# Will this change to a Trainium2 kernel pass its check?

The kernel runs 3 model parts in a row (nomic, lumina, bloom560) on the 8 cores of one Trainium2 chip. It is written with Tile and Bass and kept as a source tree under src/, which a build step joins into one file. The check builds it, runs it in the instruction-level simulator with the race detector on, and compares the outputs with a reference. The source before the change passes.

## The change

~~~diff
--- a/src/common/attention.py
+++ b/src/common/attention.py
@@ -26,7 +26,7 @@
         self.neg = None if self.single else arena.tile(tag + "_neg", [P, 2, nk // chunk, 4], F32)
         self.low = arena.tile(tag + "_low", [P, 2, 4], BF)
         self.maxima, self.ready, self.twinned = {}, {}, {}
-        self.twins_free = None
+        self.twins_free = {}
         self.free = {}
         self.n_score = self.n_st = 0
         self.stored = {}
@@ -61,7 +61,7 @@
         half = self.chunk // 2
         q, k = (x[64:128, :] for x in b.twin)
         src = b.k[0:64, :].rearrange("p (c h n) -> p c h n", h=2, n=half)[:, :, 1]
-        self.pipe.wait("vector", self.twins_free)
+        self.pipe.wait("vector", self.twins_free.get(id(b.q)) or self.twins_free.get(None))
         self.nc.vector.tensor_copy(q, b.q[0:64, :])
         last = self.nc.vector.tensor_copy(k.rearrange("p (c n) -> p c n", n=half), src)
         self.twinned[id(b.twin)] = self.pipe.mark("vector", last)
@@ -96,7 +96,7 @@
     def step(self, i, b, t, tiles):
         nc, pipe, (slot, done) = self.nc, self.pipe, self.waiting.pop(0)
         mix, prob = self.mix[i % 2], self.prob[i % 2]
-        pipe.wait("scalar", done, self.free.get(("prob", i % 2)) if t == 0 else None)
+        pipe.wait("scalar", done, self.free.get(("prob", i % 2)) if t == 0 else None, self.free.pop(("prob", i % 2, t), None))
         made = pipe.mark("scalar", nc.scalar.activation(prob[t][:, : b.w], self.st[slot][:, : b.w], ACT.Exp, scale=self.scale))
         self.free["st", slot] = made
         def add():
@@ -138,6 +138,7 @@
             if blocks[i].twin and all(b.twin is not blocks[i].twin for b in blocks[1:i]):
                 plan.insert(max(0, len(plan) - len(units) - 2), (plan[max(0, len(plan) - len(units) - 2)][0], lambda b=blocks[i]: self.make_twin(b)))
         def take(g):
+            nonlocal plan
             while plan and plan[0][0] <= g:
                 plan.pop(0)[1]()
         self.rows(0, blocks[0])
@@ -148,7 +149,7 @@
         for step in steps[:2]:
             self.scores_t(*step)
         if late:
-            late()
+            plan = sorted(plan + late(), key=lambda entry: entry[0])
         take(-1)
         for g, (i, b, t) in enumerate(steps):
             add = self.step(i, b, t, tiles)
--- a/src/lumina/qkv.py
+++ b/src/lumina/qkv.py
@@ -112,14 +112,18 @@
         for unit, warm in zip(maxima[2:], (2, 5)):
             unit()
             att.keep_warm(warm)
+        att.twins_free[id(self.q[2])] = self.marks["v", TOKENS // P - 2]
         def late():
             self.apply(n - 1)
+            att.free["mix", 0] = att.free["inv", 0] = att.free["inv", 1] = self.marks["normed", n - 1]
             self.rotate(n - 1)
+            for t in (3, 5, 7):
+                att.free["prob", 0, t] = self.marks["turned", n - 1]
+            att.free["prob", 1] = self.marks["turned", n - 1]
+            return [(2, place)]
+        def place():
             self.place(n - 1, True)
-            for i in range(2):
-                att.free["prob", i], att.free["inv", i] = self.marks["turned", n - 1], self.marks["normed", n - 1]
-            att.free["mix", 0], att.free["mix", 1] = self.marks["normed", n - 1], self.marks["home1", n - 1]
-            att.twins_free = self.marks["home1", n - 1]
+            att.free["mix", 1] = att.twins_free[None] = self.marks["home1", n - 1]
         return late
     def tiles(self):
         return (
~~~

## Review

The diff rewrites the guards that late() in src/lumina/qkv.py leaves for the attention, and splits out a place() that runs from the plan. This read of the file's lines asks which tiles rotate and apply write, and what each mark stands for.

~~~text
$ cat -n src/lumina/qkv.py | sed -n '1,75p'
1	from src.common import project
2	from src.common.kinds import ACT, ALU, BF, P
3	from src.lumina.config import BLOCK, COLS, HALF_CHUNKS, HEADS, TOKENS
4	from src.lumina.fold import V
5	TILES = ((2, "qk"), (1, "k"), (0, "q"))
6	class Heads:
7	    def __init__(self, nc, arena, consts):
8	        self.nc, self.consts = nc, consts
9	        self.v = arena.tile("l_v", [P, TOKENS // P, HEADS, 128], BF)
10	        for h in range(HEADS):
11	            nc.gpsimd.memset(self.v[:, :, h, 0:64] if h == 1 else self.v[:, :, h, 64:128], 1.0)
12	        self.q, self.k = ([arena.tile(f"l_{key}{h}", [P, TOKENS], BF) for h in range(HEADS)] for key in "qk")
13	        for tile in self.q + self.k:
14	            nc.gpsimd.memset(tile[64:128, :], 0.0)
15	        for tile in self.k:
16	            nc.gpsimd.memset(tile[64:65, :], 1.0)
17	        self.eps = arena.eps[1e-6]
18	        self.homes = {"k": self.k[0:2], "q": self.q[0:2], "qk": (self.q[2], self.k[2])}
19	        self.units = [(at, gain, b) for at, gain in TILES for b in range(2)]
20	        self.marks = {}
21	    def take(self, x, fold, tables):
22	        self.x, self.wf, self.bias, self.bv = x, fold.out, fold.bias, fold.bv
23	        self.tables, self.mats, self.turns = tables.base.tables, tables.mats, tables.tile
24	    def at(self, what, u):
25	        return self.marks.get((what, u))
26	    def project(self, u):
27	        at, _, b = self.units[u]
28	        self.pipe.wait("tensor", self.at("normed", u - 3))
29	        out = self.ps[u % 3].rearrange("p (r n) -> p r n", n=BLOCK)
30	        for c in range(HALF_CHUNKS):
31	            last = self.nc.tensor.matmul(out, self.wf[:, c, 128 * at : 128 * at + 128], self.x[:, 4 * b : 4 * b + 4, c, :],
32	                                         start=c == 0, stop=c == HALF_CHUNKS - 1)
33	        self.pipe.wait("scalar", self.pipe.mark("tensor", last), self.at("ms", u - 2))
34	        one = self.nc.scalar.activation(self.sq[u % 2], self.ps[u % 3], ACT.Square, bias=self.bias[:, at : at + 1])
35	        self.marks["sq", u] = self.pipe.mark("scalar", one)
36	    def values(self, t0):
37	        nc, pipe, v = self.nc, self.pipe, self.v
38	        pipe.wait("tensor", self.at("v", t0 - 2))
39	        for t in range(2):
40	            pairs = [(self.x[:, t0 + t, c, :], self.wf[:, c, V]) for c in range(HALF_CHUNKS)]
41	            last = project.accumulate(nc, self.pv[:, t, :], pairs + [(self.consts.ones_b[0:1, :], self.bv[0:1, :])])
42	        pipe.wait("scalar", pipe.mark("tensor", last))
43	        parts = self.pv.rearrange("p t (h e) -> p t h e", e=64)
44	        nc.scalar.copy(v[:, t0 : t0 + 2, 0:3:2, 0:64], parts[:, :, 0:3:2, :])
45	        self.marks["v", t0] = pipe.mark("scalar", nc.scalar.copy(v[:, t0 : t0 + 2, 1, 64:128], parts[:, :, 1, :]))
46	    def norm(self, u):
47	        nc, pipe, i = self.nc, self.pipe, u % 2
48	        pipe.wait("tensor", self.marks["sq", u], self.at("ln", u - 2))
49	        self.marks["ms", u] = pipe.mark("tensor", nc.tensor.matmul(self.ms[i], self.consts.head_mean, self.sq[i], start=True, stop=True))
50	        pipe.wait("scalar", self.marks["ms", u], self.at("normed", u - 2))
51	        self.marks["ln", u] = pipe.mark("scalar", nc.scalar.activation(self.rms[i], self.ms[i], ACT.Ln, bias=self.eps))
52	        pipe.wait("scalar", self.marks["ln", u])
53	        self.marks["rms", u] = pipe.mark("scalar", nc.scalar.activation(self.rms[i], self.rms[i], ACT.Exp, scale=-0.5))
54	    def apply(self, u):
55	        nc, pipe, i = self.nc, self.pipe, u % 2
56	        pipe.wait("vector", self.marks["rms", u])
57	        at = self.units[u][0]
58	        one = nc.vector.scalar_tensor_tensor(self.nrm[i], self.ps[u % 3], self.bias[:, at : at + 1], self.rms[i], ALU.add, ALU.mult)
59	        self.marks["normed", u] = pipe.mark("vector", one)
60	    def rotate(self, u):
61	        nc, pipe, i = self.nc, self.pipe, u % 2
62	        _, gain, b = self.units[u]
63	        span = slice(512 * b, 512 * b + 512)
64	        pipe.wait("vector", self.marks["normed", u], self.at("turned", u - 2))
65	        for to, table in zip((self.a[i], self.b[i]), self.tables):
66	            one = nc.vector.tensor_tensor(to, self.nrm[i], table[:, span], ALU.mult)
67	        free = [self.at("home0", u - 2), self.at("home1", u - 2)] if u < len(self.units) - 1 else self.marks["v", TOKENS // P - 2]
68	        pipe.wait("tensor", pipe.mark("vector", one), free)
69	        nc.tensor.matmul(self.turn[u], self.mats[gain][0], self.a[i], start=True, stop=False)
70	        one = nc.tensor.matmul(self.turn[u], self.mats[gain][1], self.b[i], start=False, stop=True)
71	        self.marks["turned", u] = pipe.mark("tensor", one)
72	    def place(self, u, alone=False):
73	        nc, pipe = self.nc, self.pipe
74	        _, gain, b = self.units[u]
75	        span = slice(512 * b, 512 * b + 512)
~~~

The diff's second half of src/lumina/qkv.py changes late() near line 112. This read asks what place does with its True argument, which queue or engine the home1 mark stands for, and which tiles are handed to the attention.

~~~text
$ cat -n src/lumina/qkv.py | sed -n '76,150p'
76	        both = ("scalar", nc.scalar.copy), ("scalar", nc.scalar.copy) if alone else ("vector", nc.vector.tensor_copy)
77	        for h, (engine, copy) in enumerate(both):
78	            pipe.wait(engine, self.marks["turned", u])
79	            one = copy(self.homes[gain][h][0:64, span], self.turn[u][64 * h : 64 * h + 64])
80	            self.marks[f"home{h}", u] = pipe.mark(engine, one)
81	    def run(self, att, maxima):
82	        n, self.pipe = len(self.units), att.pipe
83	        self.sq, self.nrm, self.a, self.b = (att.prob[0][2 * i : 2 * i + 2] for i in range(4))
84	        self.rms = [tile[:] for tile in att.inv]
85	        self.ms = [att.score[0][:, 512 * i : 512 * i + 512] for i in range(2)]
86	        self.turn = [att.st[u % 2][:] for u in range(n - 1)] + [att.mix[1][:]]
87	        self.ps = [att.score[1][:, 0:512], att.score[1][:, 512:1024], att.mix[0][:]]
88	        self.pv = att.mix[1][:, : 2 * COLS].rearrange("p (t n) -> p t n", t=2)
89	        att.n_score = 1
90	        for s in range(n):
91	            if s >= 3:
92	                self.place(s - 3)
93	            if s >= 1:
94	                self.norm(s - 1)
95	            self.project(s)
96	            if s >= 2:
97	                self.rotate(s - 2)
98	                self.values(2 * (s - 2))
99	            if s >= 1:
100	                self.apply(s - 1)
101	        self.rotate(n - 2)
102	        att.free["score", 1] = self.marks["normed", n - 2]
103	        maxima[0]()
104	        self.norm(n - 1)
105	        att.free["score", 0], att.free["mix", 1] = self.marks["ln", n - 1], self.marks["v", TOKENS // P - 2]
106	        att.keep_warm(3)
107	        maxima[1]()
108	        att.keep_warm(1)
109	        for u in (n - 3, n - 2):
110	            self.place(u, True)
111	            att.free["st", u % 2] = self.marks["home1", u]
112	        for unit, warm in zip(maxima[2:], (2, 5)):
113	            unit()
114	            att.keep_warm(warm)
115	        def late():
116	            self.apply(n - 1)
117	            self.rotate(n - 1)
118	            self.place(n - 1, True)
119	            for i in range(2):
120	                att.free["prob", i], att.free["inv", i] = self.marks["turned", n - 1], self.marks["normed", n - 1]
121	            att.free["mix", 0], att.free["mix", 1] = self.marks["normed", n - 1], self.marks["home1", n - 1]
122	            att.twins_free = self.marks["home1", n - 1]
123	        return late
124	    def tiles(self):
125	        return (
126	            [(t, ("tensor", "vector", "scalar")) for t in [*self.q, *self.k, self.x, self.wf]]
127	            + [(t, ("vector",)) for t in self.tables] + [(t, ("tensor",)) for t in (self.turns, self.bv, self.consts.ones_b)]
128	            + [(self.v, ("tensor", "scalar")), (self.bias, ("scalar", "vector")), (self.consts.eps, ("scalar",))]
129	        )
~~~

The diff changes make_twin and the wait of the exponential in src/common/attention.py. This read asks how the mix, prob and inv tiles are allocated, and which writers consult the free table.

~~~text
$ cat -n src/common/attention.py | sed -n '1,80p'
1	from typing import Any, Callable, NamedTuple
2	from src.common.kinds import ACT, ALU, AX, BF, EXP_SET, F32, P
3	class Block(NamedTuple):
4	    q: Any
5	    k: Any
6	    v: Callable
7	    q0: int
8	    w: int
9	    top: bool
10	    store: Callable
11	    home: Any = None
12	    twin: Any = None
13	def halves(top):
14	    low, high = slice(0, 64), slice(64, 128)
15	    return (low, high) if top else (high, low)
16	class Attention:
17	    def __init__(self, arena, pipe, consts, tag, nk, chunk, scale, prob1=None):
18	        self.nc, self.pipe, self.consts, self.nk, self.chunk, self.scale = arena.nc, pipe, consts, nk, chunk, scale
19	        self.score = [arena.bank(f"score{i}", [P, 1024]) for i in range(2)]
20	        self.st = [arena.bank(f"st{i}", [P, 512]) for i in range(2)]
21	        self.mix = [arena.bank(f"mix{i}", [P, 512]) for i in range(2)]
22	        self.probs = [arena.tile(f"{tag}_prob{i}", [P, nk // P, 512], BF) for i in range(1 if prob1 else 2)]
23	        self.prob = [[tile[:, t, :] for t in range(nk // P)] for tile in self.probs] + ([prob1] if prob1 else [])
24	        self.inv = [arena.tile(f"{tag}_inv{i}", [P, 512], F32) for i in range(2)]
25	        self.single = nk == chunk
26	        self.neg = None if self.single else arena.tile(tag + "_neg", [P, 2, nk // chunk, 4], F32)
27	        self.low = arena.tile(tag + "_low", [P, 2, 4], BF)
28	        self.maxima, self.ready, self.twinned = {}, {}, {}
29	        self.twins_free = None
30	        self.free = {}
31	        self.n_score = self.n_st = 0
32	        self.stored = {}
33	    def tiles(self):
34	        all3 = ("tensor", "vector", "scalar")
35	        out = [(t, all3) for t in self.score] + [(t, ("tensor", "vector", "scalar")) for t in self.probs]
36	        out += [(t, all3) for t in self.st]
37	        out += [(t, all3) for t in self.mix] + [(t, ("vector", "scalar")) for t in self.inv]
38	        out += [] if self.single else [(self.neg, ("vector",))]
39	        return out + [(self.low, ("tensor", "vector")), (self.consts.low, ("tensor",))]
40	    def score_units(self, i, b):
41	        def unit(t, c):
42	            slot = self.n_score % 2
43	            self.n_score += 1
44	            ps = self.score[slot]
45	            self.pipe.wait("tensor", self.free.get(("score", slot)))
46	            rows, half = slice(b.q0 + t * P, b.q0 + (t + 1) * P), self.chunk // 2
47	            both = ps[:].rearrange("p (h n) -> p h n", h=2)[:, :, :half]
48	            split = b.twin and i > 0
49	            if split:
50	                self.pipe.wait("tensor", self.twinned[id(b.twin)])
51	            for h in range(2):
52	                part, k0 = slice(64 * h, 64 * h + 64) if split else slice(0, P), c * self.chunk + h * half
53	                q, k = (b.twin[0], b.twin[1][part, c * half : (c + 1) * half]) if split and h else (b.q, b.k[part, k0 : k0 + half])
54	                last = self.nc.tensor.matmul(both[:, h], q[part, rows], k, start=True, stop=True)
55	            self.pipe.wait("vector", self.pipe.mark("tensor", last), self.free.get(("low", i % 2)) if self.single else None)
56	            out = self.low[:, i % 2, t : t + 1] if self.single else self.neg[:, i % 2, c, t : t + 1]
57	            best = self.nc.vector.reduce_max(out, both, AX.XY, negate=True)
58	            self.free["score", slot] = self.maxima[i] = self.pipe.mark("vector", best)
59	        return [lambda t=t, c=c: unit(t, c) for c in range(self.nk // self.chunk) for t in range(b.w // P)]
60	    def make_twin(self, b):
61	        half = self.chunk // 2
62	        q, k = (x[64:128, :] for x in b.twin)
63	        src = b.k[0:64, :].rearrange("p (c h n) -> p c h n", h=2, n=half)[:, :, 1]
64	        self.pipe.wait("vector", self.twins_free)
65	        self.nc.vector.tensor_copy(q, b.q[0:64, :])
66	        last = self.nc.vector.tensor_copy(k.rearrange("p (c n) -> p c n", n=half), src)
67	        self.twinned[id(b.twin)] = self.pipe.mark("vector", last)
68	    def rows(self, i, b):
69	        nc, pipe, n, slot = self.nc, self.pipe, b.w // P, self.n_score % 2
70	        self.n_score, self.turned_at, ps = self.n_score + 1, slot, self.score[slot]
71	        low, made = self.low[:, i % 2, :n], self.maxima[i]
72	        if not self.single:
73	            neg = self.neg[:, i % 2]
74	            pipe.wait("vector", made, self.free.get(("low", i % 2)))
75	            made = pipe.mark("vector", nc.vector.tensor_tensor(low, neg[:, 0, :n], neg[:, 1, :n], ALU.min))
76	        pipe.wait("tensor", made, self.free.get(("score", slot)))
77	        for t in range(n):
78	            last = nc.tensor.matmul(ps[64:65, t * P : (t + 1) * P], low[:, t : t + 1], self.consts.ident, start=True, stop=True)
79	        self.turned = self.free["low", i % 2] = pipe.mark("tensor", last)
80	    def copy_rows(self, i, b):
~~~

The diff makes plan nonlocal in take and merges the list returned by late() into it. This read asks in which order the plan entries, late, make_twin and the steps are issued.

~~~text
$ cat -n src/common/attention.py | sed -n '81,160p'
81	        nc, pipe = self.nc, self.pipe
82	        engine, copy = ("vector", nc.vector.tensor_copy) if self.single and i else ("scalar", nc.scalar.copy)
83	        pipe.wait(engine, self.turned)
84	        made = pipe.mark(engine, copy(b.q[64:65, b.q0 : b.q0 + b.w], self.score[self.turned_at][64:65, : b.w]))
85	        self.ready[i] = self.free["score", self.turned_at] = made
86	    def next_st(self):
87	        slot = self.n_st % 2
88	        self.n_st += 1
89	        self.pipe.wait("tensor", self.free.get(("st", slot)))
90	        return slot, self.st[slot]
91	    def scores_t(self, i, b, t):
92	        slot, ps = self.next_st()
93	        self.pipe.wait("tensor", self.ready[i])
94	        one = self.nc.tensor.matmul(ps[:, : b.w], b.k[:, t * P : (t + 1) * P], b.q[:, b.q0 : b.q0 + b.w], start=True, stop=True)
95	        self.waiting.append((slot, self.pipe.mark("tensor", one)))
96	    def step(self, i, b, t, tiles):
97	        nc, pipe, (slot, done) = self.nc, self.pipe, self.waiting.pop(0)
98	        mix, prob = self.mix[i % 2], self.prob[i % 2]
99	        pipe.wait("scalar", done, self.free.get(("prob", i % 2)) if t == 0 else None)
100	        made = pipe.mark("scalar", nc.scalar.activation(prob[t][:, : b.w], self.st[slot][:, : b.w], ACT.Exp, scale=self.scale))
101	        self.free["st", slot] = made
102	        def add():
103	            pipe.wait("tensor", made, self.free.get(("mix", i % 2)) if t == 0 else None)
104	            last = nc.tensor.matmul(mix[:, : b.w], b.v(t), prob[t][:, : b.w], start=t == 0, stop=t == tiles - 1)
105	            if t == tiles - 1:
106	                self.free["prob", i % 2] = pipe.mark("tensor", last)
107	        return add
108	    def end(self, i, b, part):
109	        nc, pipe, (good, sums) = self.nc, self.pipe, halves(b.top)
110	        mix, inv = self.mix[i % 2], self.inv[i % 2]
111	        if part == 0:
112	            pipe.wait("scalar", self.free["prob", i % 2], self.free.get(("inv", i % 2)))
113	            self.inverted = pipe.mark("scalar", nc.scalar.activation(inv[good, : b.w], mix[sums, : b.w], ACT.Ln))
114	        elif part == 1:
115	            pipe.wait("scalar", self.inverted)
116	            self.inverted = pipe.mark("scalar", nc.scalar.activation(inv[good, : b.w], inv[good, : b.w], ACT.Exp, scale=-1.0))
117	        else:
118	            pipe.wait("vector", self.inverted)
119	            last = pipe.mark("vector", b.store(nc.vector, mix[good, : b.w], inv[good, : b.w]))
120	            self.free["mix", i % 2] = self.free["inv", i % 2] = last
121	            self.stored[id(b.home)] = (b.home, last)
122	    def begin(self, warm=0):
123	        self.nc.scalar.preload_act_table_set(EXP_SET)
124	        self.keep_warm(warm)
125	    def keep_warm(self, n):
126	        self.pipe.wait("tensor", self.free.get(("mix", 1)))
127	        for _ in range(n):
128	            self.nc.tensor.matmul(self.mix[1][:], self.consts.ident, self.consts.low[:].rearrange("p m n -> p (m n)"), start=True, stop=True)
129	    def run(self, blocks, late=None):
130	        tiles, self.waiting = self.nk // P, []
131	        early, lead = (5, 2) if self.single else (4, 3)
132	        turn_at = lambda i: tiles - early if i else tiles - 3
133	        plan = []
134	        for i in range(1, len(blocks)):
135	            units, last = self.score_units(i, blocks[i]), turn_at(i - 1) - lead
136	            first = tiles if i > 1 else last + 3
137	            plan += [(tiles * (i - 1) + last - (len(units) - 1 - n) * first // len(units), unit) for n, unit in enumerate(units)]
138	            if blocks[i].twin and all(b.twin is not blocks[i].twin for b in blocks[1:i]):
139	                plan.insert(max(0, len(plan) - len(units) - 2), (plan[max(0, len(plan) - len(units) - 2)][0], lambda b=blocks[i]: self.make_twin(b)))
140	        def take(g):
141	            while plan and plan[0][0] <= g:
142	                plan.pop(0)[1]()
143	        self.rows(0, blocks[0])
144	        take(-2)
145	        self.keep_warm(2 if late else 0)
146	        self.copy_rows(0, blocks[0])
147	        steps = [(i, b, t) for i, b in enumerate(blocks) for t in range(tiles)]
148	        for step in steps[:2]:
149	            self.scores_t(*step)
150	        if late:
151	            late()
152	        take(-1)
153	        for g, (i, b, t) in enumerate(steps):
154	            add = self.step(i, b, t, tiles)
155	            if t == turn_at(i) + 1 and i + 1 < len(blocks):
156	                self.copy_rows(i + 1, blocks[i + 1])
157	            if i and t in (0, 2, 3):
158	                self.end(i - 1, blocks[i - 1], (0, 2, 3).index(t))
159	            if t in (1, 3):
160	                take(g)
~~~

By the diff, late() now leaves place(n - 1) in the plan at key 2. Hazards: q0/q1 read before place, the twin guard's id key and memory, prob[0] slices, prob[1]'s memory, mix[1] without its free mark, and plan order. Which lines follow take in the step loop of src/common/attention.py?

~~~text
$ cat -n src/common/attention.py | sed -n '159,200p'
159	            if t in (1, 3):
160	                take(g)
161	            if g + 2 < len(steps):
162	                self.scores_t(*steps[g + 2])
163	            add()
164	            take(g)
165	            if t == turn_at(i) and i + 1 < len(blocks):
166	                self.rows(i + 1, blocks[i + 1])
167	        for part in range(3):
168	            self.end(i, b, part)
169	def bufs(make, tag, nk, chunk, first, last, probs=2):
170	    out = [make(f"{tag}_prob{i}", nk // P * 1024, first, last) for i in range(probs)]
171	    out += [make(f"{tag}_inv{i}", 2048, first, last) for i in range(2)]
172	    out += [] if nk == chunk else [make(tag + "_neg", 8 * (nk // chunk) * 4, first, last)]
173	    return out + [make(tag + "_low", 16, first, last)]
~~~

The diff keys twins_free by id(b.q), and line 23 of src/common/attention.py accepts prob1 from outside. This search asks who builds the blocks, twins and prob1, and whether the key id(self.q[2]) can match.

~~~text
$ grep -rnE 'twin|prob1|Block\(|Attention\(|late|att\.free|\.maxima|score_units' src
src/bloom560/inputs.py:65:            project.accumulate(self.nc, ps[:, i : i + 1], ((self.wqkv[:, i, c, :], self.shifts[:, 0, c : c + 1]) for c in range(CHUNKS)))
src/bloom560/inputs.py:73:            project.accumulate(self.nc, ps[:, j : j + 1], ((self.up[:, c, cols], self.shifts[:, 1, c : c + 1]) for c in range(CHUNKS)))
src/bloom560/mlp.py:10:        project.accumulate(nc, ps[:, d, :], ((ahead.wo[r][:, cols], mix[:, r, :]) for r in range(CHUNKS)))
src/bloom560/mlp.py:30:        project.accumulate(nc, ps[:, j, :], ((ahead.up[:, c, cols], gained[:, c, :]) for c in range(CHUNKS)))
src/bloom560/mlp.py:38:        project.accumulate(nc, ps[:, d, :], ((ahead.down[:, j, cols], hid[:, j, :]) for j in range(HID_TILES)))
src/bloom560/attend.py:15:        project.accumulate(nc, ps[:, i, :], ((ahead.wqkv[:, i, c, :], gained[:, c, :]) for c in range(CHUNKS)))
src/bloom560/attend.py:29:        project.accumulate(nc, pv[:], ((h[:, c, :], ahead.wqkv[:, 2, c, :]) for c in range(CHUNKS)))
src/banks.py:5:    "xt": Banks(0, 1, 4), "xt_late": Banks(0, 1, 2), "tab": Banks(6, 1, 2), "qk": Banks(2, 1, 2), "turn": Banks(4, 1, 2), "vec": Banks(6, 1, 1), "mod": Banks(7, 1, 1),
src/common/project.py:1:def accumulate(nc, ps, pairs):
src/common/attention.py:3:class Block(NamedTuple):
src/common/attention.py:12:    twin: Any = None
src/common/attention.py:17:    def __init__(self, arena, pipe, consts, tag, nk, chunk, scale, prob1=None):
src/common/attention.py:22:        self.probs = [arena.tile(f"{tag}_prob{i}", [P, nk // P, 512], BF) for i in range(1 if prob1 else 2)]
src/common/attention.py:23:        self.prob = [[tile[:, t, :] for t in range(nk // P)] for tile in self.probs] + ([prob1] if prob1 else [])
src/common/attention.py:28:        self.maxima, self.ready, self.twinned = {}, {}, {}
src/common/attention.py:29:        self.twins_free = None
src/common/attention.py:40:    def score_units(self, i, b):
src/common/attention.py:48:            split = b.twin and i > 0
src/common/attention.py:50:                self.pipe.wait("tensor", self.twinned[id(b.twin)])
src/common/attention.py:53:                q, k = (b.twin[0], b.twin[1][part, c * half : (c + 1) * half]) if split and h else (b.q, b.k[part, k0 : k0 + half])
src/common/attention.py:58:            self.free["score", slot] = self.maxima[i] = self.pipe.mark("vector", best)
src/common/attention.py:60:    def make_twin(self, b):
src/common/attention.py:62:        q, k = (x[64:128, :] for x in b.twin)
src/common/attention.py:64:        self.pipe.wait("vector", self.twins_free)
src/common/attention.py:67:        self.twinned[id(b.twin)] = self.pipe.mark("vector", last)
src/common/attention.py:71:        low, made = self.low[:, i % 2, :n], self.maxima[i]
src/common/attention.py:129:    def run(self, blocks, late=None):
src/common/attention.py:135:            units, last = self.score_units(i, blocks[i]), turn_at(i - 1) - lead
src/common/attention.py:138:            if blocks[i].twin and all(b.twin is not blocks[i].twin for b in blocks[1:i]):
src/common/attention.py:139:                plan.insert(max(0, len(plan) - len(units) - 2), (plan[max(0, len(plan) - len(units) - 2)][0], lambda b=blocks[i]: self.make_twin(b)))
src/common/attention.py:145:        self.keep_warm(2 if late else 0)
src/common/attention.py:150:        if late:
src/common/attention.py:151:            late()
src/nomic/attend.py:26:    att = Attention(arena, pipe, consts, "n", TOKENS, KEY_CHUNK, SCALE)
src/nomic/attend.py:27:    own = [Block(q[0], k[0], lambda t: v[:, t, 0, :], q0, w, True, _own_store(send[0], q0, w), send[0]) for q0, w in QUERY_BLOCKS]
src/nomic/attend.py:28:    both = [Block(q[1], k[1], lambda t: v[:, t, 1, :], q0, w, False, _shared_store(send[1], q0, consts.mask), send[1])
src/nomic/attend.py:35:        for unit in att.score_units(0, blocks[0]):
src/nomic/qkv.py:26:        project.accumulate(nc, ps[:], ((self.sel[which][:, c, :], self.xt[:, c, n0 : n0 + w]) for c in range(CHUNKS)))
src/nomic/qkv.py:52:            pipe.wait("tensor", att.free.get(("mix", slot)))
src/nomic/qkv.py:55:                last = project.accumulate(nc, ps[:, t, :], ((self.xt[:, c, tok], self.sel[2][:, c, :]) for c in range(CHUNKS)))
(61 lines in all)
~~~

Line 23 takes prob1 from outside, but the 40 lines stopped before src/lumina, so the builder is not shown. The diff's late() lies in src/lumina. Which blocks, twins and prob1 does src/lumina/attend.py, the counterpart of the printed src/nomic/attend.py, build?

~~~text
$ cat -n src/lumina/attend.py | sed -n '1,70p'
1	from src.common import exchange
2	from src.common.attention import Attention, Block, halves
3	from src.common.kinds import ALU, BF, P
4	from src.lumina.config import BLOCK, HEADS, QUERY_BLOCKS, SCALE, TOKENS
5	WARM = 14
6	def _store(send, top, q0, w):
7	    good, _ = halves(top)
8	    out = send[good, q0 // BLOCK : (q0 + w) // BLOCK, :]
9	    cut = lambda x: x.rearrange("p (s n) -> p s n", n=BLOCK)
10	    return lambda vector, mix, inv: vector.tensor_tensor(out, cut(mix), cut(inv), ALU.mult)
11	def attend(nc, tc, arena, pipe, consts, heads):
12	    q, k, v = heads.q, heads.k, heads.v
13	    send = [arena.tile(f"l_send{h}", [P if h == 1 else 64, 8, BLOCK], BF) for h in range(HEADS)]
14	    flat = heads.x[:].rearrange("p r c n -> p (r c n)")
15	    att = Attention(arena, pipe, consts, "l", TOKENS, TOKENS, SCALE, [flat[:, 512 * t : 512 * t + 512] for t in range(TOKENS // P)])
16	    kt = arena.tile("l_kt", [P, HEADS, TOKENS // 2], BF)
17	    wf = heads.wf[:].rearrange("p c n -> p (c n)")
18	    twins = [(wf[:, h * TOKENS : (h + 1) * TOKENS], kt[:, h, :]) for h in range(HEADS)]
19	    blocks = [
20	        Block(q[h], k[h], lambda t, h=h: v[:, t, h, :], q0, w, h != 1, _store(send[h], h != 1, q0, w), send[h], twins[h])
21	        for h in (2, 0, 1) for q0, w in QUERY_BLOCKS[h]
22	    ]
23	    pipe.begin()
24	    with tc.tile_critical(name="l_att", done=pipe.done):
25	        att.begin(WARM)
26	        maxima = att.score_units(0, blocks[0])
27	        with nc.named_scope("l_qkv"):
28	            late = heads.run(att, maxima)
29	        att.run(blocks, late)
30	        pipe.close(att.tiles() + heads.tiles() + [(kt, ("tensor", "vector"))], att.stored.values())
31	    recv = [arena.tile(f"l_recv{i}", [P if i == 0 else 64, 8, BLOCK], BF) for i in range(2)]
32	    groups = [[(recv[1][:], send[2][:])], [(recv[0][0:64], send[0][:]), (recv[0][64:128], send[1][64:128])]]
33	    exchange.all_to_all(tc, groups, "R p S n -> S p R n")
34	    return recv
~~~

This search, made from the twin and prob1 names of src/common/attention.py, asks which lines of src/lumina place the l_ tiles in memory.

~~~text
$ grep -rnE 'twin|prob1|"l_|^(TOKENS|KEY_CHUNK|QUERY|HEADS|CHUNK|BLOCK|HALF)|attention\.bufs|bufs\(|heads\.run|\.release|\.alias|TOKENS, ' src/lumina
src/lumina/mix.py:9:        pair = arena.tile("l_pair", [P, 4, BLOCK], BF)
src/lumina/mix.py:22:    x2 = arena.tile("l_x2", [P, DIM], F32)
src/lumina/mix.py:23:    stats = norm.RowStats(nc, arena, "l_ln", P, DIM)
src/lumina/mix.py:32:    project.keep_warm(nc, arena, consts, "l_turned0", 8)
src/lumina/mix.py:34:    hat = arena.tile("l_hat2", [P, DIM], BF)
src/lumina/mix.py:35:    both = arena.tile("l_h2both", [P, 2, CHUNKS, BLOCK], BF)
src/lumina/mix.py:43:            transpose.tokens_to_features(nc, arena, consts, ("l_turned0", "l_turned1"), hat[:, part], h2[:, cols], scale[:, cols],
src/lumina/config.py:1:TOKENS, HALF_DIM, DIM, HIDDEN = 1024, 768, 1536, 4096
src/lumina/config.py:2:CHUNKS, HALF_CHUNKS, TILES = DIM // 128, HALF_DIM // 128, TOKENS // 128
src/lumina/config.py:3:HEADS, COLS = 3, 192
src/lumina/config.py:4:BLOCK = 128
src/lumina/config.py:6:QUERY_BLOCKS = (((0, 512), (512, 512)), ((0, 512), (512, 256), (768, 256)), ((0, 512), (512, 512)))
src/lumina/output.py:6:    out = arena.tile("l_first", [P, 8, 16], BF)
src/lumina/tables.py:11:        self.tile = arena.tile("l_turns", [P, len(GAINS), 2, P], BF)
src/lumina/mlp.py:6:    partner.swap(tc, "l_h2", both[:, 1], both[:, 0])
src/lumina/mlp.py:11:    part, theirs = arena.tile("l_part", [P, DIM], BF), arena.tile("l_parts", [P, DIM], BF)
src/lumina/mlp.py:14:    partner.swap(tc, "l_part", theirs[:], part[:])
src/lumina/plan.py:6:    Buf("l_vec_rows", 256, "n.att", "n.att"),
src/lumina/plan.py:7:    Buf("l_vec", 24 * 4, "n.att", "l.qkv"),
src/lumina/plan.py:8:    *[Buf(f"l_{k}_nat", TILES * 32 * 2, "n.mix", "n.ffn2") for k in ("cos", "sin")],
src/lumina/plan.py:9:    *[Buf(f"l_{k}_wide", TILES * 256, "n.ffn", "n.ffn2") for k in ("cos", "sin")],
src/lumina/plan.py:10:    *[Buf(f"l_{k}", TOKENS * 2, "n.ffn2", "l.att") for k in ("cos", "sin")],
src/lumina/plan.py:11:    Buf("l_cond", CHUNKS * 2, "n.mix", "n.ffn"),
src/lumina/plan.py:12:    Buf("l_wmod", 2 * 3 * MOD_COLS * 256, "n.in", "n.ffn"),
src/lumina/plan.py:13:    Buf("l_mymod", MOD_COLS * 4, "n.ffn", "n.ffn"),
src/lumina/plan.py:14:    Buf("l_modrow", 512, "n.ffn", "n.ffn"),
src/lumina/plan.py:15:    Buf("l_modrows", 512, "n.ffn", "n.rest"),
src/lumina/plan.py:16:    Buf("l_mod", 72 * 4, "n.ffn", "l.ffn"),
src/lumina/plan.py:17:    Buf("l_gate_a", DIM * 2, "l.qkv", "l.mix"),
src/lumina/plan.py:18:    Buf("l_gate_m", DIM * 2, "l.mix", "l.out"),
src/lumina/plan.py:19:    Buf("l_scale1", 2 * CHUNKS * 4, "n.in", "l.ffn"),
src/lumina/plan.py:20:    Buf("l_mod0b", CHUNKS * 2, "n.ffn2", "n.rest"),
src/lumina/plan.py:21:    Buf("l_mod0w", CHUNKS * 256, "n.ffn2", "n.rest"),
src/lumina/plan.py:22:    *[Buf(f"l_w{h}", HALF_CHUNKS * 3 * COLS * 2, "n.mix", "n.rest") for h in range(2)],
src/lumina/plan.py:23:    Buf("l_wf", HALF_CHUNKS * 3 * COLS * 2, "n.ffn2", "l.att"),
src/lumina/plan.py:24:    Buf("l_fold", 2 * 3 * COLS * 4, "n.ffn2", "n.ffn2"),
src/lumina/plan.py:25:    Buf("l_bqk", 3 * 4, "n.ffn", "l.att"),
src/lumina/plan.py:26:    Buf("l_bv", COLS * 2, "n.ffn", "l.att"),
src/lumina/plan.py:27:    Buf("l_hat", HALF_CHUNKS * BLOCK * 2, "l.in", "l.in"),
src/lumina/plan.py:28:    Buf("l_xn", HALF_CHUNKS * BLOCK * 2, "l.in", "l.qkv"),
(91 lines in all)
~~~

Hand count for 8 tiles: block 1 units carry keys -1, 0, 2, 3, its twin -1; block 2's twin goes to index 9-4-2=3, key 2. The stable sort puts place (2) after it, so q[0] is copied before its home. Do the docs say how the simulator reports unordered or unwritten accesses?

~~~text
$ grep -rnE '[Rr]ace detect|uninit|unwritten|never written|NaN' docs
(library or docs, not printed)
~~~

The same hazard turns on what a wait of None does and how a mark orders two engines. This search asks which file defines the pipe used by pipe.wait and pipe.mark.

~~~text
$ grep -rnE 'def (wait|mark|begin|close|done)\(|class .*Pipe' src/common
src/common/norm.py:15:    def close(self, eps, load=True):
src/common/pipe.py:2:class Pipe:
src/common/pipe.py:7:    def begin(self):
src/common/pipe.py:11:    def mark(self, engine, inst):
src/common/pipe.py:15:    def wait(self, engine, *marks):
src/common/pipe.py:20:    def close(self, tiles, early=()):
src/common/attention.py:122:    def begin(self, warm=0):
~~~

src/common/pipe.py defines the pipe. Does a wait of None add any order?

~~~text
$ cat -n src/common/pipe.py | sed -n '1,40p'
1	ENGINES = ("tensor", "vector", "scalar")
2	class Pipe:
3	    def __init__(self, tc, name):
4	        self.nc = tc.nc
5	        self.sems = {e: tc.alloc_semaphore(f"{name}_{e}") for e in ENGINES}
6	        self.begin()
7	    def begin(self):
8	        self.count = dict.fromkeys(ENGINES, 0)
9	        self.seen = {e: dict.fromkeys(ENGINES, 0) for e in ENGINES}
10	        self.done = {}
11	    def mark(self, engine, inst):
12	        inst.then_inc(self.sems[engine], 1)
13	        self.count[engine] += 1
14	        return engine, self.count[engine]
15	    def wait(self, engine, *marks):
16	        for mark in (m for x in marks for m in (x if isinstance(x, list) else [x])):
17	            if mark is not None and self.seen[engine][mark[0]] < mark[1]:
18	                getattr(self.nc, engine).wait_ge(self.sems[mark[0]], mark[1])
19	                self.seen[engine][mark[0]] = mark[1]
20	    def close(self, tiles, early=()):
21	        for engine in ENGINES:
22	            mine = [tile[:] for tile, engines in tiles if engine in engines]
23	            if self.count[engine]:
24	                self.done[(self.sems[engine], self.count[engine])] = mine
25	        for tile, (engine, count) in early:
26	            self.done.setdefault((self.sems[engine], count), []).append(tile[:])
~~~

The early copy of q[0] would read bytes that nothing in src/lumina/qkv.py has yet written. This search asks whether the library's simulator raises on such a read.

~~~text
$ grep -rnE '[Uu]ninit|unwritten|class .*Race|RaceError|race_detect' lib/concourse
(library or docs, not printed)
~~~

Pipe.wait adds nothing for None, and at line 176 of lib/concourse/timeline_sim.py the field check_uninitialized_reads has the default True. Open: real timing of the copy against home0, and who last held q[0]'s bytes. The scalar copy probably finishes while vector still reduces, so a race is likelier than an unwritten read. Which failure does the check report?

## Verdict

1. late() now defers place(5), which writes q[0] and q[1], columns 512 to 1023, on scalar, to plan key 2. Before, it was issued before take(-1), and each make_twin waited for home1.
2. prob[0]: slices 3, 5, 7 (nrm, a, b of unit 5, qkv.py:83) wait for turned(5). The unit 4 readers of slices 0, 2, 4, 6 and the ms reader of slice 1 precede scores_t on tensor, which the exponential awaits. Closed.
3. prob[1] is x (attend.py:14-15), last read by tensor before turned(5). Closed.
4. Twin of head 2 overlays wf; the scalar mark v 6 follows values(6) and home0(1). The id matches q[2]. Closed.
5. mix[1]: place(5) is issued at g=2, before block 1 and its add; its mark is set by then. Closed.
6. Twin of head 0: the plan is [twin2 -1, units -1, 0, 2, 3, then 3, 5, 7, 9]. Its index is 9-4-2=3, key 2 (attention.py:135-139). The sort is stable and place is appended, so this twin is taken before place. twins_free has neither id(q[0]) nor None, so Pipe.wait emits nothing. Vector reads q[0][0:64, :], while scalar home0(5) writes columns 512 to 1023, after waiting only for turned(5). Nothing orders the two. This fires.
7. Open: if the read came first on unwritten bytes, it would be a bad read; scalar is likely ahead, so a data race is expected.

Forecast: data race.

## The check

~~~text
tile_stack_nomic_lumina_bloom560.py: 45 modules, 2044 lines
E   concourse.bass_interp.WorkerRaceCondition: Worker process crashed during simulation: 1 (exit code 1), 2 (exit code 1), 3 (exit code 1), 4 (exit code 1), 5 (exit code 1), 6 (exit code 1), 7 (exit code 1), 8 (exit code 1)
E   Worker 1 raised bass_rust.RaceCondition: Single-core race (core 0)
E   READ(l_q0_1354) without proper synchronization with prior op WRITE(l_q0_1354) which is Activation instruction #190, but this READ is only synchronized with Activation instructions through #187.
E   Prior Instruction I-3201 : ACT TensorCopy out=[dt.bfloat16@l_q0_1354_set+512:[[1024, 64], [1, 512]]] in=[dt.float32@mix1_2879_set:[[512, 64], [1, 512]]]  update:S[att_scalar]++1 layer=timed_kernel/l_att
E   Current Instruction I-3194 : DVE TensorCopy out=[dt.bfloat16@l_wf_1782_set+221184:[[3456, 64], [1, 1024]]] in=[dt.bfloat16@l_q0_1354_set:[[1024, 64], [1, 1024]]]  layer=timed_kernel/l_att
E   Prior WRITE AP: PhysicalAccessPattern(ap=[[1024, 64], [1, 512]], offset=512, dtype=dt.bfloat16, dynamic_ap_info=None, memref='l_q0_1354', memsetref='l_q0_1354_set', shape_register=None, bass_ap=None)
E   Current READ AP: PhysicalAccessPattern(ap=[[1024, 64], [1, 1024]], offset=0, dtype=dt.bfloat16, dynamic_ap_info=None, memref='l_q0_1354', memsetref='l_q0_1354_set', shape_register=None, bass_ap=None)
E   Shadow view of prior WRITE:1716
E   Shadow view of current READ:1724
E   Prior Instruction Traceback:
E     File "test_sim_stack_nomic_lumina_bloom560.py", line 1161, in test_tile_stack_nomic_lumina_bloom560
E       _rtest()
E     File "test_sim_stack_nomic_lumina_bloom560.py", line 867, in test_tile_stack_nomic_lumina_bloom560
E       _ret = tile_stack_nomic_lumina_bloom560_kernel(tc, ins, outs)
E     File "src/main.py:17, in tile_stack_nomic_lumina_bloom560_kernel
E       schedule__run(tc, ins, outs)
E     File "src/schedule.py:48, in schedule__run
E       schedule___layers(nc, tc, arena, stream, consts, common_pipe__Pipe(tc, "att"), ins, outs)
E     File "src/schedule.py:127, in schedule___layers
E       recv = lumina_attend__attend(nc, tc, arena, pipe, consts, heads)
E     File "src/lumina/attend.py:29, in lumina_attend__attend
E       att.run(blocks, late)
E     File "src/common/attention.py:165, in run
E       take(g)
E     File "src/common/attention.py:143, in take
E       plan.pop(0)[1]()
E     File "src/lumina/qkv.py:125, in place
E       self.place(n - 1, True)
E     File "src/lumina/qkv.py:79, in place
E       one = copy(self.homes[gain][h][0:64, span], self.turn[u][64 * h : 64 * h + 64])
E   Current Instruction Traceback:
E     File "test_sim_stack_nomic_lumina_bloom560.py", line 1161, in test_tile_stack_nomic_lumina_bloom560
E       _rtest()
E     File "test_sim_stack_nomic_lumina_bloom560.py", line 867, in test_tile_stack_nomic_lumina_bloom560
E       _ret = tile_stack_nomic_lumina_bloom560_kernel(tc, ins, outs)
E     File "src/main.py:17, in tile_stack_nomic_lumina_bloom560_kernel
E       schedule__run(tc, ins, outs)
E     File "src/schedule.py:48, in schedule__run
E       schedule___layers(nc, tc, arena, stream, consts, common_pipe__Pipe(tc, "att"), ins, outs)
E     File "src/schedule.py:127, in schedule___layers
...
E     File "src/common/attention.py:65, in make_twin
E       self.nc.vector.tensor_copy(q, b.q[0:64, :])
E   caused by RuntimeError: in instruction I-3194: OpDebugInfo(OpDebugInfoData { op_name: None, tensorizer_id: None, filename: Some("tile_stack_nomic_lumina_bloom560.py"), lineno: Some(1070), bass_funcname: Some("common_attention__Attention.make_twin"), kernel_name: Some("test_tile_stack_nomic_lumina_bloom560:timed_kernel/l_att"), 
E   (The other workers' errors are in this exception's `raised`, and on stderr.)
1 failed
~~~

## Finding the cause

The check reported a data race: the vector copy in make_twin reads l_q0 without order after the scalar home0 write made by place, as the hand-worked plan order gave. This patch asks whether putting place ahead of the other key 2 entries, with its time otherwise kept, removes that race and leaves no other.

The message names a DVE TensorCopy of l_q0 into l_wf (make_twin for head 0) and the ACT TensorCopy from mix1 into l_q0 at offset 512 (home0 of unit 5). In src/common/attention.py the twin of block 2 enters the plan at index 9-4-2=3 and takes key 2. The change's line plan = sorted(plan + late(), ...) appends (2, place); sorted is stable, so place comes after the twin and one score unit of key 2. The twin is therefore emitted while twins_free has only the key of q[2]; both lookups give None, and Pipe.wait emits nothing. The later scalar write is unordered with the vector read. With late() first in the sum, place precedes the twin, which then finds twins_free[None] and waits for home1 of unit 5.

~~~diff
--- a/src/common/attention.py
+++ b/src/common/attention.py
@@ -149,7 +149,7 @@
         for step in steps[:2]:
             self.scores_t(*step)
         if late:
-            plan = sorted(plan + late(), key=lambda entry: entry[0])
+            plan = sorted(late() + plan, key=lambda entry: entry[0])
         take(-1)
         for g, (i, b, t) in enumerate(steps):
             add = self.step(i, b, t, tiles)
~~~

The kernel likely passes: place is issued at g=2 just before the twin of head 0, whose vector copy then waits for home1, a scalar mark later than home0. The twin of head 2 stays early, guarded by the last values mark.

~~~text
tile_stack_nomic_lumina_bloom560.py: 45 modules, 2044 lines
Relative error of output 0 in the simulator: 3.917e-03
Relative error of output 1 in the simulator: 4.541e-03
Relative error of output 2 in the simulator: 6.202e-03
1 passed
~~~

## Why

In src/common/attention.py the changed run appends (2, place) to the plan, and the stable sort leaves it behind the head 0 make_twin, which also has key 2. When that twin is issued, twins_free holds neither id(q[0]) nor None, so Pipe.wait emits nothing. The vector copy reads l_q0 rows 0 to 63, and nothing orders it with the scalar home0 copy of unit 5 into columns 512 to 1023. The failing run reported a RaceCondition on this pair. The version with late() + plan passed; that edit both issued the write first and supplied the home1 mark, so the runs do not separate the two. Here the head 0 twin held when place(5) was issued and its home1 mark recorded before make_twin looked up its guard, and failed when the lookup came first.

Read before the verdict: src/lumina/qkv.py:1-75, src/lumina/qkv.py:76-150, src/common/attention.py:1-80, src/common/attention.py:81-160, src/common/attention.py:159-200, src/lumina/attend.py:1-70, src/common/pipe.py:1-40.
